# Will this change to a Trainium2 kernel pass its check?

The kernel runs 3 model parts in a row (bertl, olmo1, exaone) on the 8 cores of one Trainium2 chip. It is written with Tile and Bass and kept as a source tree under src/, which a build step joins into one file. The check builds it, runs it in the instruction-level simulator with the race detector on, and compares the outputs with a reference. The source before the change passes.

## The change

~~~diff
--- a/src/bertl/attend.py
+++ b/src/bertl/attend.py
@@ -1,6 +1,7 @@
 from src.bertl.flip import flip, target
 from src.common.base import ACT, ALU, BF, P, X
 from src.common.order import end
+from src.common.warm import fill
 UNITS = [(b, i, h) for b in range(2) for i in range(3) for h in range(2)]
 N = len(UNITS)
 def project(k, w, b, bank):
@@ -32,6 +33,7 @@
                 nc.tensor.wait_ge(out_ve.sem, 1 if u == 0 else 5)
                 nc.tensor.wait_ge(out_ac.sem, 1 if u == 0 else 3)
             e = slice(h * 64, h * 64 + 64)
+            fill(k, sbank[u % 3], 2)
             scored.up(nc.tensor.matmul(sbank[u % 3][:, 0:384], t[f"b_qt{b}"][e, i * P : (i + 1) * P], t[f"b_kt{b}"][e, :], start=True, stop=True))
         def turn(u):
             nc.tensor.wait_ge(scaled.sem, u + 1)
@@ -148,7 +150,7 @@
                 send_mix(0)
         send_mix(1)
         end(ends, made, t["b_wq"], t["b_wk"], t["b_wv"], t["b_xt0"], t["b_xt1"], *(t[f"b_x{i}"] for i in (3, 4, 5)))
-        end(ends, mixed, *(t[f"b_{n}{b}"] for n in ("qt", "kt", "v", "pT") for b in range(2)), t["ident"], t["b_p"])
+        end(ends, mixed, *(t[f"b_{n}{b}"] for n in ("qt", "kt", "v", "pT") for b in range(2)), t["ident"], t["zero"], t["b_p"])
         end(ends, out_ac, t["b_mix"], t["b_bk"], *k.bank)
         end(ends, out_ve, t["b_bq"], t["b_bv"])
         end(ends, by_ve, *k.bank)
--- a/src/bertl/loads.py
+++ b/src/bertl/loads.py
@@ -20,11 +20,11 @@
         at = pid * g.tok + (256 if n == "A" else 0)
         for q in range(g.parts):
             k.nc.sync.dma_start(out=t[f"b_xo{n}"][q * g.tok : (q + 1) * g.tok, :], in_=k.ins["bertl_x"][bass.ds(at, g.tok), q * g.width : (q + 1) * g.width])
+    vectors(k, ROWS[:3])
     k.stream.feed("b_wup", [(t["b_wup"], [(t["b_wup"][:], k.ins["bertl_w_up"][:, :].rearrange("(k p) c -> p k c", p=P))])])
     k.stream.feed("b_wdn", [(t["b_wdn"], [(t["b_wdn"][:], k.ins["bertl_w_down"][:, :].rearrange("(p j) c -> p j c", p=P))])])
-def vectors(k):
-    for r, v in ROWS:
-        for n, g in GROUPS:
-            for dst, src in spread(k.t[f"b_{r}{n}"], k.ins[f"bertl_{v}"], g):
-                k.nc.gpsimd.dma_start(out=dst, in_=src)
+def vectors(k, which):
+    k.stream.feed("b_rows", [(k.t[f"b_{r}{n}"], spread(k.t[f"b_{r}{n}"], k.ins[f"bertl_{v}"], g)) for n, g in GROUPS for r, v in which])
+def third(k):
+    vectors(k, ROWS[3:])
 
--- a/src/common/consts.py
+++ b/src/common/consts.py
@@ -11,6 +11,7 @@
     ("half", 2848, (P, 1), F32),
     ("eps5", 2880, (P, 2), F32),
     ("eps6", 2912, (P, 2), F32),
+    ("zero", 2944, (P, 1), BF),
 ]
 def table(first, last):
     return [(*row, first, last) for row in TABLE]
@@ -22,7 +23,7 @@
             nc.gpsimd.affine_select(t[name][:], t[name][:], pattern=[[-1, P]], compare_op=ALU.not_equal, fill=value, base=-s, channel_multiplier=1)
     def keep(name, pattern, op, value, base=0, mult=1):
         nc.gpsimd.affine_select(t[name][:], t[name][:], pattern=pattern, compare_op=op, fill=value, base=base, channel_multiplier=mult)
-    for name in ("ident", "causal", "swap", "mean2", "mean4", "eye16"):
+    for name in ("zero", "ident", "causal", "swap", "mean2", "mean4", "eye16"):
         fill(name, 0.0)
     fill("ones", 1.0)
     fill("own16", 1.0)
--- a/src/common/stream.py
+++ b/src/common/stream.py
@@ -10,7 +10,7 @@
             done = {}
             with self.k.tc.tile_critical(name=f"{name}{i}", done=done):
                 if gate and not i:
-                    queue.wait_ge(gate.sem, gate.past + gate.n + 1)
+                    queue.wait_ge(gate[0].sem, gate[0].past + gate[0].n + gate[1])
                 for tensor, parts in loads[i : i + RING]:
                     sem = self.sems[self.i % RING]
                     self.i += 1
--- /dev/null
+++ b/src/common/warm.py
@@ -0,0 +1,12 @@
+from src.common.base import P
+from src.common.order import end
+def fill(k, bank, n):
+    zero = k.t["zero"]
+    for _ in range(n):
+        ins = k.nc.tensor.matmul(bank[:], zero[:].to_broadcast([P, P]), zero[:].to_broadcast([P, 512]), start=True, stop=True, skip_group_check=True)
+    return ins
+def bridge(k, bank, n):
+    with k.section("warm") as ends:
+        k.pe[2].up(fill(k, k.bank[bank], n))
+        end(ends, k.pe[2], k.bank[bank], k.t["zero"])
+
--- a/src/olmo1/attend.py
+++ b/src/olmo1/attend.py
@@ -1,5 +1,6 @@
 from src.common.base import ACT, ALU, BF, P, X
 from src.common.order import end
+from src.common.warm import fill
 UNITS = [(h, i) for h in range(2) for i in range(4)]
 N = len(UNITS)
 def run(k):
@@ -19,6 +20,7 @@
             if u >= 3:
                 nc.tensor.wait_ge(exped.sem, u - 2)
             bank, m = sbank[u % 3], width(u)
+            fill(k, bank, 2)
             nc.tensor.matmul(bank[:, 0:m], t[f"o_q{h}"][:, i * P : m], t[f"o_k{h}"][:, 0:m], start=True, stop=False)
             scored.up(nc.tensor.matmul(bank[:, i * P : m], t["ident"][:], t["causal"][:], start=False, stop=True))
         def turn(u):
@@ -90,7 +92,7 @@
             if u == 6:
                 send_mix(0)
         send_mix(1)
-        end(ends, mixed, *(t[f"o_{n}{h}"] for n in "qk" for h in range(2)), t["o_v"], p, pT, t["ident"], t["causal"])
+        end(ends, mixed, *(t[f"o_{n}{h}"] for n in "qk" for h in range(2)), t["o_v"], p, pT, t["ident"], t["causal"], t["zero"])
         for h in range(2):
             end(ends, sent, t[f"o_mix{h}"], mbank[h], at=h + 1)
         end(ends, by_ve, *sbank, *tbank, sm)
--- a/src/olmo1/loads.py
+++ b/src/olmo1/loads.py
@@ -8,8 +8,8 @@
         k.stream.feed("o_cs", [(t[f"o_cs{i}"], [(t[f"o_cs{i}"][:, :, h * 64 : h * 64 + 64], src) for h in range(2)])])
     vecs = [(t["vecs"][16 * i : 16 * i + 16, :], I[n][:].rearrange("(k p) -> k p", p=P)) for i, n in enumerate(("olmo1_g_a", "exaone_g_a2", "exaone_g_m2"))]
     k.stream.feed("vecs", [(t["vecs"], vecs)])
-def projections(k):
-    k.stream.feed("o_raw", [(k.t[f"o_raw{n}"], [(k.t[f"o_raw{n}"][:], k.ins[f"olmo1_w_{n}"][:, :].rearrange("(k p) c -> p k c", p=P))]) for n in "qkv"])
+def projections(k, names):
+    k.stream.feed("o_raw", [(k.t[f"o_raw{n}"], [(k.t[f"o_raw{n}"][:], k.ins[f"olmo1_w_{n}"][:, :].rearrange("(k p) c -> p k c", p=P))]) for n in names])
 def output(k, lo, hi, gate=None):
     wo = k.ins["olmo1_w_o"]
     k.stream.feed(f"o_wo{lo}", [(k.t[f"o_wo{i}"], [(k.t[f"o_wo{i}"][:], wo[i * P : (i + 1) * P, :])]) for i in range(lo, hi)], gate=gate)
--- a/src/schedule.py
+++ b/src/schedule.py
@@ -5,6 +5,7 @@
 from src.common.base import BF
 from src.common.exchange import gather, meeting, scatter
 from src.common.first import Stores, to_first
+from src.common.warm import bridge
 from src.exaone import attend as e_attend, close as e_close, ffn as e_ffn, keys as e_keys, loads as e_loads, out as e_out
 from src.exaone import plan as e_plan, qkv as e_qkv
 from src.olmo1 import attend as o_attend, close as o_close, enter as o_enter, ffn as o_ffn, fold as o_fold, loads as o_loads, out as o_out
@@ -23,13 +24,16 @@
     t = k.t
     b_loads.first(k)
     consts.make(k.nc, t)
-    b_loads.vectors(k)
+    b_loads.second(k)
     o_loads.first(k)
-    b_loads.second(k)
-    o_loads.projections(k)
+    o_loads.projections(k, "qk")
+    b_loads.third(k)
+    o_loads.projections(k, "v")
+    bridge(k, 7, 8)
     b_flip.run(k)
     b_attend.run(k)
     o_tables.run(k)
+    bridge(k, 7, 10)
     with meeting(k, [t["b_got"]]) as m:
         scatter(m, 0, t["b_got"][:], t["b_mix"][:])
     o_fold.run(k, "q")
@@ -40,17 +44,18 @@
             gather(m, i, t[f"b_xg{n}"][:], t[f"b_x1t{n}"][:])
     o_fold.run(k, "k")
     o_fold.run(k, "v")
-    o_loads.output(k, 0, 8, gate=k.pe[0])
-    e_loads.past(k, "k")
+    bridge(k, 7, 16)
+    e_loads.past(k, "k", gate=(k.pe[0], 1))
+    o_loads.output(k, 0, 6)
     b_ffn.up(k, "A")
     with meeting(k, [t[f"b_yg{i}"] for i in range(3)]) as m:
         for i in range(2):
             b_ffn.down(k, "A", 4 * i, 4 * i + 4, t[f"b_yp{i}"])
             scatter(m, i, t[f"b_yg{i}"][:], t[f"b_yp{i}"][:])
         b_ffn.up(k, "B")
+        o_loads.hidden(k, "g", gate=(k.pe[1], 8))
         b_ffn.down(k, "B", 0, 8, t["b_yp2"])
         scatter(m, 2, t["b_yg2"][:], t["b_yp2"][:])
-    o_loads.hidden(k, "g", gate=k.pe[3])
     b_close.run(k, "A", ["b_yg0", "b_yg1"])
     with meeting(k, [t["o_ng"]]) as m:
         o_enter.run(k)
@@ -58,9 +63,10 @@
     b_close.run(k, "B", ["b_yg2"])
     o_enter.residual(k)
     e_keys.run(k)
+    bridge(k, 7, 10)
 def olmo1(k):
     t = k.t
-    o_loads.output(k, 8, 16, gate=k.pe[0])
+    o_loads.output(k, 6, 16, gate=(k.pe[0], 1))
     o_loads.hidden(k, "u")
     o_qkv.run(k)
     y0 = {n: k.nc.dram_tensor(f"y0{n}", [8, 128, g.width], BF) for n, g in GROUPS}
@@ -72,12 +78,14 @@
     with meeting(k, [t["o_got0"], t["o_got1"]]) as m:
         for h in range(2):
             scatter(m, h, t[f"o_got{h}"][:], t[f"o_mix{h}"][:])
+    bridge(k, 7, 12)
     o_out.project(k)
     with meeting(k, [t["o_hgA"], t["o_hgB"]]) as m:
         for i, n in enumerate("AB"):
             o_out.norm(k, n)
             gather(m, i, t[f"o_hg{n}"][:], t[f"o_ht{n}"][:])
-    o_loads.down(k, gate=k.pe[0])
+    bridge(k, 6, 14)
+    o_loads.down(k, gate=(k.pe[0], 1))
     e_loads.attention(k)
     e_loads.past(k, "v")
     o_ffn.gate_up(k, "A", 0, 16)
~~~

## Review

The diff adds a zero tile, moves the b_rows loads, o_loads.output and o_loads.hidden, and adds bridge calls on bank 7 and bank 6. The question for src/schedule.py is where each moved load stands among the stages before the change and which sections surround it.

~~~text
$ cat -n src/schedule.py | sed -n '1,80p'
1	from src.bertl import attend as b_attend, close as b_close, ffn as b_ffn, flip as b_flip, loads as b_loads, out as b_out
2	from src.bertl import plan as b_plan
3	from src.bertl.config import GROUPS
4	from src.common import consts
5	from src.common.base import BF
6	from src.common.exchange import gather, meeting, scatter
7	from src.common.first import Stores, to_first
8	from src.exaone import attend as e_attend, close as e_close, ffn as e_ffn, keys as e_keys, loads as e_loads, out as e_out
9	from src.exaone import plan as e_plan, qkv as e_qkv
10	from src.olmo1 import attend as o_attend, close as o_close, enter as o_enter, ffn as o_ffn, fold as o_fold, loads as o_loads, out as o_out
11	from src.olmo1 import plan as o_plan, qkv as o_qkv, tables as o_tables
12	LIFE = ["start", "b_flip", "b_qkv", "b_attend", "b_out", "b_up", "b_down", "b_close", "o_enter", "e_keys", "o_qkv", "o_attend", "o_out"]
13	LIFE += ["o_ffnA", "o_closeA", "e_qkv", "e_attend", "e_flip", "e_mix", "o_upB", "e_out", "e_norm", "e_ffn", "o_downB", "o_closeB", "e_close", "end"]
14	def place(k, arena):
15	    for table in (consts.table("start", "end"), b_plan.table(), o_plan.table(), e_plan.table()):
16	        arena.place(table, LIFE)
17	def run(k):
18	    k.stores = Stores(k)
19	    bertl(k)
20	    olmo1(k)
21	    group_b(k)
22	def bertl(k):
23	    t = k.t
24	    b_loads.first(k)
25	    consts.make(k.nc, t)
26	    b_loads.vectors(k)
27	    o_loads.first(k)
28	    b_loads.second(k)
29	    o_loads.projections(k)
30	    b_flip.run(k)
31	    b_attend.run(k)
32	    o_tables.run(k)
33	    with meeting(k, [t["b_got"]]) as m:
34	        scatter(m, 0, t["b_got"][:], t["b_mix"][:])
35	    o_fold.run(k, "q")
36	    b_out.project(k)
37	    with meeting(k, [t["b_xgA"], t["b_xgB"]]) as m:
38	        for i, (n, g) in enumerate(GROUPS):
39	            b_out.norm(k, n, g)
40	            gather(m, i, t[f"b_xg{n}"][:], t[f"b_x1t{n}"][:])
41	    o_fold.run(k, "k")
42	    o_fold.run(k, "v")
43	    o_loads.output(k, 0, 8, gate=k.pe[0])
44	    e_loads.past(k, "k")
45	    b_ffn.up(k, "A")
46	    with meeting(k, [t[f"b_yg{i}"] for i in range(3)]) as m:
47	        for i in range(2):
48	            b_ffn.down(k, "A", 4 * i, 4 * i + 4, t[f"b_yp{i}"])
49	            scatter(m, i, t[f"b_yg{i}"][:], t[f"b_yp{i}"][:])
50	        b_ffn.up(k, "B")
51	        b_ffn.down(k, "B", 0, 8, t["b_yp2"])
52	        scatter(m, 2, t["b_yg2"][:], t["b_yp2"][:])
53	    o_loads.hidden(k, "g", gate=k.pe[3])
54	    b_close.run(k, "A", ["b_yg0", "b_yg1"])
55	    with meeting(k, [t["o_ng"]]) as m:
56	        o_enter.run(k)
57	        gather(m, 0, t["o_ng"][:], t["o_nt"][:])
58	    b_close.run(k, "B", ["b_yg2"])
59	    o_enter.residual(k)
60	    e_keys.run(k)
61	def olmo1(k):
62	    t = k.t
63	    o_loads.output(k, 8, 16, gate=k.pe[0])
64	    o_loads.hidden(k, "u")
65	    o_qkv.run(k)
66	    y0 = {n: k.nc.dram_tensor(f"y0{n}", [8, 128, g.width], BF) for n, g in GROUPS}
67	    with meeting(k, list(y0.values()), "first0") as m:
68	        for i, n in enumerate("AB"):
69	            to_first(k, m, i, y0[n][:, :, :], lambda r: [(y0[n][r, :, :], t[f"b_y0{n}"][:])])
70	    o_loads.gain(k)
71	    o_attend.run(k)
72	    with meeting(k, [t["o_got0"], t["o_got1"]]) as m:
73	        for h in range(2):
74	            scatter(m, h, t[f"o_got{h}"][:], t[f"o_mix{h}"][:])
75	    o_out.project(k)
76	    with meeting(k, [t["o_hgA"], t["o_hgB"]]) as m:
77	        for i, n in enumerate("AB"):
78	            o_out.norm(k, n)
79	            gather(m, i, t[f"o_hg{n}"][:], t[f"o_ht{n}"][:])
80	    o_loads.down(k, gate=k.pe[0])
~~~

Lines 43, 53, 63 and 80 of src/schedule.py hold the four gates before the change; o_loads.hidden stood after scatter 2. Because the diff turns a gate into a pair, the question is which functions and callers in src/ carry a gate or k.pe.

~~~text
$ grep -rnE 'gate\b|\.pe\b|_mm\b|class Count|\.past\b|def past|k\.stream\b|o_wg|o_raw' src
src/olmo1/tables.py:5:    pe, ve = k.pe[0], k.ve[0]
src/olmo1/close.py:5:    pe, ve = k.pe[3], k.ve[3]
src/olmo1/plan.py:6:    rows = [(f"o_raw{n}", at * KB, (P, 16, 256), BF, "start", "b_up") for n, at in zip("qkv", (19, 27, 85))]
src/olmo1/plan.py:21:    rows += [(f"o_wg{i}", (35 + 4 * i) * KB, (P, 2, 1024), BF, "b_close", "o_upB") for i in range(8)]
src/olmo1/fold.py:5:    raw, col = t[f"o_raw{n}"], 256 * "qkv".index(n)
src/olmo1/enter.py:7:    ve, pe = k.ve[3], k.pe[3]
src/olmo1/ffn.py:5:    made = {"g": k.pe[0], "u": k.pe[1]}
src/olmo1/ffn.py:40:    made, by_ve, by_ac = k.pe[2], k.ve[1], k.ac[1]
src/olmo1/loads.py:8:        k.stream.feed("o_cs", [(t[f"o_cs{i}"], [(t[f"o_cs{i}"][:, :, h * 64 : h * 64 + 64], src) for h in range(2)])])
src/olmo1/loads.py:10:    k.stream.feed("vecs", [(t["vecs"], vecs)])
src/olmo1/loads.py:12:    k.stream.feed("o_raw", [(k.t[f"o_raw{n}"], [(k.t[f"o_raw{n}"][:], k.ins[f"olmo1_w_{n}"][:, :].rearrange("(k p) c -> p k c", p=P))]) for n in "qkv"])
src/olmo1/loads.py:13:def output(k, lo, hi, gate=None):
src/olmo1/loads.py:15:    k.stream.feed(f"o_wo{lo}", [(k.t[f"o_wo{i}"], [(k.t[f"o_wo{i}"][:], wo[i * P : (i + 1) * P, :])]) for i in range(lo, hi)], gate=gate)
src/olmo1/loads.py:16:def hidden(k, n, gate=None):
src/olmo1/loads.py:17:    src = k.ins["olmo1_w_gate" if n == "g" else "olmo1_w_up"]
src/olmo1/loads.py:18:    k.stream.feed(f"o_w{n}", [(k.t[f"o_w{n}{i}"], [(k.t[f"o_w{n}{i}"][:], src[i * 256 : (i + 1) * 256, :].rearrange("(k p) c -> p k c", p=P))]) for i in range(8)], gate=gate)
src/olmo1/loads.py:20:    k.stream.feed("o_gm", [(k.t["o_gm"], spread(k.t["o_gm"], k.ins["olmo1_g_m"], G))])
src/olmo1/loads.py:21:def down(k, gate=None):
src/olmo1/loads.py:23:    k.stream.feed("o_wd", [(k.t[f"o_wd{j}"], [(k.t[f"o_wd{j}"][:], wd[j * P : (j + 1) * P, :])]) for j in range(8)], gate=gate)
src/olmo1/attend.py:7:    scored, flipped, mixed, _ = k.pe
src/olmo1/attend.py:51:            maxed.up(nc.vector.tensor_reduce(sm[:, u % 4, 0:1], sbank[u % 3][:, 0 : width(u)], X, ALU.max, negate=True))
src/olmo1/qkv.py:7:    made, swapped, valued, _ = k.pe
src/olmo1/out.py:6:    nc, t, made = k.nc, k.t, k.pe[0]
src/olmo1/out.py:21:    ve, pe, kept = k.ve[3], k.pe[3], k.ac[3]
src/main.py:7:COLS = {"bertl": "w_q w_k w_v w_up", "olmo1": "w_q w_k w_v w_gate w_up", "exaone": "w_q w_k w_v w_gate w_up"}
src/main.py:18:        k.stream = Stream(k)
src/bertl/flip.py:11:    flipped, by_ve, by_ac = k.pe[0], k.ve[0], k.ac[0]
src/bertl/close.py:7:    ve, pe = k.ve[3], k.pe[3]
src/bertl/ffn.py:6:    made, done = k.pe[0], k.ac[0]
src/bertl/ffn.py:22:    made, by_ve, by_ac = k.pe[1], k.ve[0], k.ac[1]
src/bertl/loads.py:10:        k.stream.feed("b_first", [(t[n], [(t[n][:], loads[n])]) for n in names], queue)
src/bertl/loads.py:18:    k.stream.feed("b_wo", [(t[f"b_wo{i}"], [(t[f"b_wo{i}"][:], wo[:, 2 * i : 2 * i + 2, :])]) for i in range(4)])
src/bertl/loads.py:23:    k.stream.feed("b_wup", [(t["b_wup"], [(t["b_wup"][:], k.ins["bertl_w_up"][:, :].rearrange("(k p) c -> p k c", p=P))])])
src/bertl/loads.py:24:    k.stream.feed("b_wdn", [(t["b_wdn"], [(t["b_wdn"][:], k.ins["bertl_w_down"][:, :].rearrange("(p j) c -> p j c", p=P))])])
src/bertl/attend.py:17:    scored, flipped, made, mixed = k.pe
src/bertl/attend.py:83:            maxed.up(nc.vector.tensor_reduce(sm[:, u % 4, 0:1], sbank[u % 3][:, 0:384], X, ALU.max, negate=True))
src/bertl/out.py:6:    nc, t, made = k.nc, k.t, k.pe[0]
src/bertl/out.py:21:    ve, pe = k.ve[3], k.pe[3]
src/schedule.py:43:    o_loads.output(k, 0, 8, gate=k.pe[0])
src/schedule.py:44:    e_loads.past(k, "k")
(72 lines in all)
~~~

The grep showed o_wg tiles at (35 + 4 * i) KB in life b_close to o_upB at line 21 of src/olmo1/plan.py, and made = k.pe[1] at line 22 of src/bertl/ffn.py; it was cut at 40 of 72 lines, so the list of gate users is incomplete. Question: where in memory are the olmo1 tiles and their lives?

~~~text
$ cat -n src/olmo1/plan.py | sed -n '1,50p'
1	from src.common.arena import KB
2	from src.common.base import BF, F32, P
3	def wo_life(i):
4	    return "b_qkv" if i < 3 else "b_out" if i < 12 else "b_up"
5	def table():
6	    rows = [(f"o_raw{n}", at * KB, (P, 16, 256), BF, "start", "b_up") for n, at in zip("qkv", (19, 27, 85))]
7	    rows += [("o_wf", 163 * KB, (P, 8, 768), BF, "b_out", "o_qkv"), ("o_fold", 175 * KB, (P, 4, 256), F32, "b_out", "b_up")]
8	    rows += [(f"o_cs{i}", (179 + i) * KB, (P, 4, P), BF, "start", "b_flip") for i in range(2)]
9	    rows += [("vecs", 181 * KB, (48, P), BF, "start", "b_flip"), ("cols", 205 * KB + 512, (P, 48), F32, "b_flip", "end")]
10	    rows += [("o_cst", 193 * KB, (P, 2, 512), BF, "b_flip", "o_qkv")]
11	    rows += [("o_n0", 96 * KB, (P, 512), BF, "b_close", "o_enter"), ("o_nt", 97 * KB, (P, 512), BF, "b_close", "o_enter")]
12	    rows += [("o_ng", 175 * KB, (P, 8, 512), BF, "o_enter", "o_qkv")]
13	    rows += [("o_rope", 183 * KB, (P, 4, 512), BF, "o_qkv", "o_qkv")]
14	    rows += [(f"o_{n}{h}", (187 + 2 * h + i) * KB, (P, 512), BF, "o_qkv", "o_attend") for h in range(2) for i, n in enumerate("qk")]
15	    rows += [("o_v", 191 * KB, (P, 4, 256), BF, "o_qkv", "o_attend")]
16	    rows += [("o_p", 183 * KB, (P, 4, 512), BF, "o_attend", "o_attend"), ("o_pT", 195 * KB, (P, 3, 512), BF, "o_attend", "o_attend")]
17	    rows += [(f"o_mix{h}", (198 + h) * KB, (P, 8, 64), BF, "o_attend", "o_out") for h in range(2)]
18	    rows += [(f"o_got{h}", (200 + h) * KB, (P, 8, 64), BF, "o_attend", "o_out") for h in range(2)]
19	    rows += [("o_sm", 205 * KB + 704, (P, 4, 4), F32, "o_attend", "o_attend"), ("o_st0", 205 * KB + 768, (P, 12), F32, "b_close", "o_enter")]
20	    rows += [(f"o_wo{i}", (99 + 4 * i) * KB, (P, 2048), BF, wo_life(i), "o_out") for i in range(16)]
21	    rows += [(f"o_wg{i}", (35 + 4 * i) * KB, (P, 2, 1024), BF, "b_close", "o_upB") for i in range(8)]
22	    rows += [(f"o_wu{i}", (67 + 4 * i) * KB, (P, 2, 1024), BF, "o_qkv", "o_upB") for i in range(8)]
23	    rows += [(f"o_wd{j}", (99 + 4 * j) * KB, (P, 2048), BF, "o_ffnA", "o_downB") for j in range(8)]
24	    rows += [("o_gm", 175 * KB, (P, 512), BF, "o_attend", "o_out"), ("o_hid", 131 * KB, (P, 8, 256), BF, "o_ffnA", "o_downB")]
25	    rows += [("o_u", 195 * KB, (P, 512), F32, "o_out", "o_out")]
26	    rows += [("o_sg", 163 * KB, (P, 2, 256), BF, "o_ffnA", "o_upB")]
27	    for i, n in enumerate("AB"):
28	        rows += [
29	            (f"o_yd{n}", (202 + i) * KB, (P, 512), BF, "o_enter", "o_out"),
30	            (f"o_x1{n}", (167 + 2 * i) * KB, (P, 512), F32, "o_out", "o_close" + n),
31	            (f"o_h2{n}", (171 + i) * KB, (P, 512), BF, "o_out", "o_out"),
32	            (f"o_ht{n}", (173 + i) * KB, (P, 512), BF, "o_out", "o_ffnA"),
33	            (f"o_hg{n}", (176 + 8 * i) * KB, (P, 8, 512), BF, "o_out", "o_ffnA" if n == "A" else "o_upB"),
34	            (f"o_st{n}", 205 * KB + 832 + 64 * i, (P, 12), F32, "o_out", "o_out"),
35	            (f"o_all{n}", (51 + 8 * i) * KB, (P, 8, 512), BF, "e_out", "end"),
36	            (f"o_y1{n}", (164 + i) * KB, (P, 512), BF, "o_close" + n, "end"),
37	        ]
38	    for i in range(2):
39	        rows += [(f"o_yp{i}", (135 + 4 * i) * KB, (P, 8, 256), BF, "o_ffnA", "o_closeB"), (f"o_yg{i}", (143 + 4 * i) * KB, (P, 8, 256), BF, "o_ffnA", "o_closeB")]
40	    return rows
~~~

The same grep left open which bertl tiles lie from 35 KB to 67 KB while the down stage of group B still runs, which matters because the diff feeds o_wg before that stage. Question: which offsets and lives does src/bertl/plan.py give b_wdn, b_wup and the row tiles?

~~~text
$ cat -n src/bertl/plan.py | sed -n '1,50p'
1	from src.bertl.config import GROUPS, ROWS
2	from src.common.arena import KB
3	from src.common.base import BF, F32, P
4	def table():
5	    rows = [(f"b_x{i}", (99 + 2 * i) * KB, (P, 1024), BF, "start", "b_flip") for i in range(6)]
6	    rows += [(f"b_xt{b}", (111 + 6 * b) * KB, (P, 8, 384), BF, "b_flip", "b_attend") for b in range(2)]
7	    rows += [(f"b_w{n}", (123 + 2 * i) * KB, (P, 8, P), BF, "start", "b_attend") for i, n in enumerate("qkv")]
8	    for b in range(2):
9	        rows += [(f"b_{n}t{b}", 129 * KB + 768 * (2 * i + b), (P, 384), BF, "b_qkv", "b_attend") for i, n in enumerate("qk")]
10	        rows += [(f"b_v{b}", 132 * KB + 768 * b, (P, 3, P), BF, "b_qkv", "b_attend")]
11	        rows += [(f"b_pT{b}", 136 * KB + 512 + 4608 * b, (P, 2, 3, 384), BF, "b_attend", "b_attend")]
12	    rows += [("b_p", 133 * KB + 512, (P, 4, 384), BF, "b_attend", "b_attend"), ("b_sm", 145 * KB + 512, (P, 4, 4), F32, "b_attend", "b_attend")]
13	    rows += [(f"b_wo{i}", (147 + 4 * i) * KB, (P, 2, 1024), BF, "start", "b_out") for i in range(4)]
14	    for i, (n, _) in enumerate(ROWS):
15	        rows += [(f"b_{n}A", (183 + i) * KB, (P, 512), BF, "start", "b_close"), (f"b_{n}B", 189 * KB + 512 * i, (P, 256), BF, "start", "b_close")]
16	    rows += [(f"b_b{n}", 192 * KB + 32 * i, (P, 4 if n == "up" else 1), F32, "start", "b_down") for i, n in enumerate(("q", "k", "up"))]
17	    rows += [("b_bv", 192 * KB + 256, (P, P), BF, "start", "b_attend")]
18	    rows += [("b_mix", 199 * KB + 512, (P, 8, 96), BF, "b_attend", "b_out"), ("b_got", 201 * KB, (P, 8, 96), BF, "b_attend", "b_out")]
19	    rows += [("b_wup", 35 * KB, (P, 8, 512), BF, "start", "b_down"), ("b_wdn", 43 * KB, (P, 4, 1024), BF, "start", "b_down")]
20	    for n, g in GROUPS:
21	        a = n == "A"
22	        size = g.width * 2
23	        rows += [
24	            (f"b_z{n}", (195 if a else 197) * KB, (P, g.width), F32, "b_out", "b_close"),
25	            (f"b_xo{n}", (198 if a else 199) * KB, (P, g.width), BF, "start", "b_out"),
26	            (f"b_xg{n}", (51 if a else 59) * KB, (P, 8, g.width), BF, "b_out", "b_down"),
27	            (f"b_hid{n}", (63 if a else 67) * KB, (P, 4, 8 * g.tok), BF, "b_up", "b_down"),
28	            (f"b_x1{n}", 93 * KB + (0 if a else 1024), (P, g.width), BF, "b_out", "b_close"),
29	            (f"b_x1t{n}", 94 * KB + (512 if a else 1536), (P, g.width), BF, "b_out", "b_up"),
30	            (f"b_st{n}", 98 * KB + (0 if a else 64), (P, 12), F32, "b_out", "b_close"),
31	            (f"b_y0{n}", 204 * KB + (0 if a else 1024), (P, g.width), BF, "b_close", "o_out"),
32	        ]
33	    rows += [(f"b_yp{i}", (69 + 4 * i) * KB, (P, 8, 256), BF, "b_down", "b_close") for i in range(3)]
34	    rows += [(f"b_yg{i}", (81 + 4 * i) * KB, (P, 8, 256), BF, "b_down", "b_close") for i in range(3)]
35	    return rows
~~~

The grep put made = k.pe[1] at line 22 of src/bertl/ffn.py, the semaphore that the new hidden gate names with the count 8. Question: how many increments does b_ffn.down make on k.pe[1], and what does each section end release?

~~~text
$ cat -n src/bertl/ffn.py | sed -n '1,60p'
1	from src.bertl.config import A, B
2	from src.common.base import ACT, P
3	from src.common.order import end
4	def up(k, name):
5	    nc, t, g = k.nc, k.t, A if name == "A" else B
6	    made, done = k.pe[0], k.ac[0]
7	    xg, hid, n = t[f"b_xg{name}"], t[f"b_hid{name}"], 8 * g.tok
8	    with k.section(f"b_up{name}") as ends:
9	        for j in range(4):
10	            bank = k.bank[j]
11	            for kt in range(8):
12	                q, b = divmod(kt, g.width // P)
13	                at = b * P + q * g.tok
14	                ins = nc.tensor.matmul(bank[:, 0:n], t["b_wup"][:, kt, j::4], xg[:, :, at : at + g.tok], start=kt == 0, stop=kt == 7)
15	            made.up(ins)
16	            nc.scalar.wait_ge(made.sem, j + 1)
17	            done.up(nc.scalar.activation(hid[:, j, :], bank[:, 0:n], ACT.Gelu_apprx_tanh, bias=t["b_bup"][:, j : j + 1], scale=1.0))
18	        end(ends, made, xg, t["b_wup"])
19	        end(ends, done, hid, t["b_bup"], *k.bank[0:4])
20	def down(k, name, lo, hi, out):
21	    nc, t, g = k.nc, k.t, A if name == "A" else B
22	    made, by_ve, by_ac = k.pe[1], k.ve[0], k.ac[1]
23	    hid, n = t[f"b_hid{name}"], 8 * g.tok
24	    to = out[:].rearrange("p s (b c) -> p s b c", c=g.tok)
25	    with k.section(f"b_down{name}{lo}") as ends:
26	        for i, c in enumerate(range(lo, hi)):
27	            bank = k.bank[4 + i % 4]
28	            if i >= 4:
29	                nc.tensor.wait_ge(*((by_ve if i % 2 else by_ac).sem, (i - 4) // 2 + 1))
30	            for j in range(4):
31	                ins = nc.tensor.matmul(bank[:, 0:n], t["b_wdn"][:, j, c * P : (c + 1) * P], hid[:, j, :], start=j == 0, stop=j == 3)
32	            made.up(ins)
33	            src = bank[:, 0:n].rearrange("p (s c) -> p s c", s=8)
34	            if i % 2:
35	                nc.vector.wait_ge(made.sem, i + 1)
36	                by_ve.up(nc.vector.tensor_copy(to[:, :, i, :], src))
37	            else:
38	                nc.scalar.wait_ge(made.sem, i + 1)
39	                by_ac.up(nc.scalar.copy(to[:, :, i, :], src))
40	        end(ends, made, t["b_wdn"], hid)
41	        end(ends, by_ve, out, *k.bank[4:8])
42	        end(ends, by_ac, out, *k.bank[4:8])
~~~

The reads showed o_wg2 and o_wg3 at 43 and 47 KB, on b_wdn at 43 KB, while the down stage at line 31 of src/bertl/ffn.py still reads b_wdn after the moved feed; b_down makes 8 k.pe[1] increments for group B by lines 26 and 32. Question: how does Stream.feed order its queue and gate against sections?

~~~text
$ cat -n src/common/stream.py | sed -n '1,40p'
1	RING = 24
2	class Stream:
3	    def __init__(self, k):
4	        self.k, self.i = k, 0
5	        self.sems = [k.tc.alloc_semaphore(f"load{i}") for i in range(RING)]
6	    def feed(self, name, loads, queue=None, gate=None):
7	        nc = self.k.nc
8	        queue = queue or nc.sync
9	        for i in range(0, len(loads), RING):
10	            done = {}
11	            with self.k.tc.tile_critical(name=f"{name}{i}", done=done):
12	                if gate and not i:
13	                    queue.wait_ge(gate.sem, gate.past + gate.n + 1)
14	                for tensor, parts in loads[i : i + RING]:
15	                    sem = self.sems[self.i % RING]
16	                    self.i += 1
17	                    for dst, src in parts:
18	                        queue.dma_start(out=dst, in_=src).then_inc(sem, 16)
19	                    done[sem, 16 * len(parts)] = [tensor[:]]
20	def spread(dst, vec, g):
21	    return [(dst[q * g.tok : (q + 1) * g.tok, :], vec[q * g.width : (q + 1) * g.width].partition_broadcast(g.tok)) for q in range(g.parts)]
~~~

The plan lines leave open what arena.place does with lives and offsets of overlapping tiles. Question: what do the lines of src/common/arena.py do with a tile whose bytes overlap an earlier tile?

~~~text
$ grep -rnE . src/common/arena.py
1:from src.common.base import BF, F32, P
2:KB = 1024
3:SIZE = 206 * KB
4:class Arena:
5:    def __init__(self, k, stack):
6:        self.k, nc = k, k.nc
7:        stack.enter_context(nc.sbuf_tensor("arena", [P, SIZE // 4], F32))
8:        self.base, self.placed = nc.sbuf_base - SIZE, []
9:        k.bank = [nc.alloc_psum_tensor(f"bank{i}", [P, 512], F32) for i in range(8)]
10:    def place(self, table, life):
11:        for name, at, shape, dtype, first, last in table:
12:            size = (2 if dtype == BF else 4) * _product(shape[1:])
13:            a, b = life.index(first), life.index(last)
14:            assert at % 32 == 0 and at + size <= SIZE and a <= b, name
15:            for other, lo, hi, c, d in self.placed:
16:                assert at >= hi or at + size <= lo or a > d or b < c, f"{name} meets {other}"
17:            self.placed.append((name, at, at + size, a, b))
18:            self.k.t[name] = self.k.nc.alloc_sbuf_tensor_at(name, list(shape), dtype, offset=self.base + at)
19:def _product(shape):
20:    n = 1
21:    for s in shape:
22:        n *= s
23:    return n
~~~

The counters past and n are used by the gate in the diff, and up, end and section by the ffn code, but none of their definitions has been printed. Question: where in src/common are up, past, n, end and section defined, and how do they count?

~~~text
$ grep -rnE . src/common/order.py
1:from contextlib import contextmanager
2:class Count:
3:    def __init__(self, tc, name):
4:        self.sem, self.n, self.past = tc.alloc_semaphore(name), 0, 0
5:    def up(self, ins, by=1):
6:        ins.then_inc(self.sem, by)
7:        self.n += by
8:        return self.n
9:class Kit:
10:    def __init__(self, tc, ins, outs):
11:        self.tc, self.nc, self.ins, self.outs = tc, tc.nc, ins, outs
12:        for name, n in (("pe", 4), ("ac", 4), ("ve", 5), ("po", 3)):
13:            setattr(self, name, [Count(tc, f"{name}{i}") for i in range(n)])
14:        self.counts = [*self.pe, *self.ac, *self.ve, *self.po]
15:        self.t = {}
16:    @contextmanager
17:    def section(self, name):
18:        for c in self.counts:
19:            c.past, c.n = c.past + c.n, 0
20:        ends, done = [], {}
21:        with self.tc.tile_critical(name=name, done=done):
22:            yield ends
23:            for c in self.counts:
24:                if c.n:
25:                    done[c.sem, c.n] = []
26:            for c, n, tensors in ends:
27:                done.setdefault((c.sem, n), []).extend(x[:] for x in tensors)
28:def end(ends, count, *tensors, at=None):
29:    ends.append((count, count.n if at is None else at, tensors))
30:def after(engine, count):
31:    engine.wait_ge(count.sem, count.n)
~~~

Arena lines 14 to 18 assert alignment, size and that the lives of tiles on shared bytes do not meet, and place tensors at fixed offsets; Stream lines 12 and 13 add the gate wait on the queue; in order.py Count.up adds to n at line 7, and Kit.section, lines 16 to 27, moves n into past and fills done. None names an order of o_wg2 against b_wdn. Question: where does the library define tile_critical and overlap tracking?

~~~text
$ grep -rnE 'def tile_critical|overlap|def .*critical|class .*Critical|alloc_sbuf_tensor_at' lib/concourse
(library or docs, not printed)
~~~

The printed sources in src/ do not show how Tile orders a critical section against an earlier section that wrote other tensors at the same bytes. Question: what do the docs pages say of tile_critical, its done table and tensors that share an address?

~~~text
$ grep -rnE 'tile_critical|critical section|overlap|same bytes|same address|alloc_sbuf_tensor_at' docs
(library or docs, not printed)
~~~

The grep pointed to docs/trainium-docs/programming-models/02-tile.md, lines 118 to 160, on sections, their done table and tensors placed on shared bytes. Question: does a write to o_wg2 before a read of b_wdn make the later section wait on the load?

~~~text
$ cat -n docs/trainium-docs/programming-models/02-tile.md | sed -n '118,180p'
(library or docs, not printed)
~~~

Line 154 of docs/trainium-docs/programming-models/02-tile.md answers yes: if alloc_sbuf_tensor_at put two tensors on shared bytes under different names, with no SBTensorHandle of one's own, uses of the two are kept in order outside section bodies and at the edges of sections, as if they met in a single tensor. The feed and the down stage are separate sections, so the read of b_wdn waits for o_wg2. Open are refusal by e_loads.past without a gate parameter, an unconverted gate caller, and tiles meeting zero at 2944. Question: what do all gate lines in src show?

~~~text
$ grep -rnE 'gate=|def past|def table|205 \* KB|"eps6"|\("zero"' src
src/olmo1/config.py:2:HEADS, SCALE, EPS = 2, 0.088388348, "eps6"
src/olmo1/plan.py:5:def table():
src/olmo1/plan.py:9:    rows += [("vecs", 181 * KB, (48, P), BF, "start", "b_flip"), ("cols", 205 * KB + 512, (P, 48), F32, "b_flip", "end")]
src/olmo1/plan.py:19:    rows += [("o_sm", 205 * KB + 704, (P, 4, 4), F32, "o_attend", "o_attend"), ("o_st0", 205 * KB + 768, (P, 12), F32, "b_close", "o_enter")]
src/olmo1/plan.py:34:            (f"o_st{n}", 205 * KB + 832 + 64 * i, (P, 12), F32, "o_out", "o_out"),
src/olmo1/enter.py:14:        end(ends, ve, y, n0, t["o_nt"], t["o_st0"], k.bank[2], k.bank[5], t["eps6"])
src/olmo1/loads.py:13:def output(k, lo, hi, gate=None):
src/olmo1/loads.py:15:    k.stream.feed(f"o_wo{lo}", [(k.t[f"o_wo{i}"], [(k.t[f"o_wo{i}"][:], wo[i * P : (i + 1) * P, :])]) for i in range(lo, hi)], gate=gate)
src/olmo1/loads.py:16:def hidden(k, n, gate=None):
src/olmo1/loads.py:18:    k.stream.feed(f"o_w{n}", [(k.t[f"o_w{n}{i}"], [(k.t[f"o_w{n}{i}"][:], src[i * 256 : (i + 1) * 256, :].rearrange("(k p) c -> p k c", p=P))]) for i in range(8)], gate=gate)
src/olmo1/loads.py:21:def down(k, gate=None):
src/olmo1/loads.py:23:    k.stream.feed("o_wd", [(k.t[f"o_wd{j}"], [(k.t[f"o_wd{j}"][:], wd[j * P : (j + 1) * P, :])]) for j in range(8)], gate=gate)
src/olmo1/attend.py:51:            maxed.up(nc.vector.tensor_reduce(sm[:, u % 4, 0:1], sbank[u % 3][:, 0 : width(u)], X, ALU.max, negate=True))
src/olmo1/out.py:30:        end(ends, ve, h2, tmp, t[f"o_ht{name}"], sbank, fbank, t["o_u"], t["o_gm"], t["eps6"])
src/bertl/plan.py:4:def table():
src/bertl/attend.py:83:            maxed.up(nc.vector.tensor_reduce(sm[:, u % 4, 0:1], sbank[u % 3][:, 0:384], X, ALU.max, negate=True))
src/schedule.py:43:    o_loads.output(k, 0, 8, gate=k.pe[0])
src/schedule.py:53:    o_loads.hidden(k, "g", gate=k.pe[3])
src/schedule.py:63:    o_loads.output(k, 8, 16, gate=k.pe[0])
src/schedule.py:80:    o_loads.down(k, gate=k.pe[0])
src/common/stream.py:6:    def feed(self, name, loads, queue=None, gate=None):
src/common/consts.py:13:    ("eps6", 2912, (P, 2), F32),
src/common/consts.py:15:def table(first, last):
src/common/consts.py:31:    for name, eps in (("eps5", 1e-5), ("eps6", 1e-6)):
src/exaone/plan.py:3:def table():
src/exaone/plan.py:14:    rows += [("e_vn", 166 * KB + 544, (16, 64), BF, "e_qkv", "e_mix"), ("e_qT", 205 * KB, (P, 5, 16), BF, "e_attend", "e_attend")]
src/exaone/plan.py:21:    rows += [("e_t", 175 * KB, (P, 256), F32, "e_out", "e_close"), ("e_ss", 205 * KB + 160, (P, 2, 16), F32, "e_out", "e_close")]
src/exaone/loads.py:3:def past(k, n, gate=None):
src/exaone/loads.py:5:    k.stream.feed(f"e_{n}p", [(k.t[f"e_{n}p{i}"], [(k.t[f"e_{n}p{i}"][:].rearrange("p b c e -> p b (c e)"), src[:, 4 * i : 4 * i + 4])]) for i in range(4)], gate=gate)
~~~

The grep answered that src/exaone/loads.py line 3 takes a gate and that the four gate callers of src/schedule.py are all changed by the diff; it did not print every offset table row. A remaining question for this check is whether the moved o_wg feed and b_ffn.down for group B wait on each other.

## Verdict

1. The diff moves o_loads.hidden "g" from line 53 of src/schedule.py, behind the last b_ffn.down, to before b_ffn.down B, with the gate k.pe[1] and 8.
2. src/olmo1/plan.py line 21 puts o_wg2 and o_wg3 at 43 and 47 KB. src/bertl/plan.py line 19 puts b_wdn at 43 KB with 4 * 1024 * 2 bytes, so 43 to 51 KB. The life tables (b_close against b_down) keep the arena assertion silent.
3. Before, the load came later in program order than the last reader of b_wdn, so Tile made it wait for that reader.
4. Now the feed's queue waits for past + n + 8 on k.pe[1] (stream.py line 13). Those 8 increments come from b_ffn.down B, one per column block (ffn.py lines 26 to 32).
5. By 02-tile.md line 154, uses of two tensors that alloc_sbuf_tensor_at put on shared bytes under different names, with no SBTensorHandle of one's own, are kept in order at the edges of sections. The matmul at ffn.py line 31 reads b_wdn later in program order, so it waits for the o_wg2 and o_wg3 loads. Those wait behind the gate for the matmuls: a cycle.
6. Closed: exaone/loads.py line 3 accepts a gate, and the diff leaves none of the four old gate callers with a bare count. Open: banks 7 and 6 in the bridges, sbank columns under fill, e_kp offsets and rows near 2944, which were not read. The cycle weighs most.

Forecast: deadlock.

## The check

~~~text
tile_stack_bertl_olmo1_exaone.py: 39 modules, 1511 lines
E   concourse.bass_interp.DeadlockException: Deadlock detected!
Core 3 deadlocked waiting for Sem102 (pe1), sem=20 is_ge 22 in I-8798
Core 3 deadlocked waiting for Sem102 (pe1), sem=20 is_ge 28 in I-8785
Core 3 deadlocked waiting for Sem102 (pe1), sem=20 is_ge 21 in I-8797
Core 3 deadlocked waiting for Sem138 (load21), sem=32 is_ge 48 in I-8796
Core 3 deadlocked waiting for Sem106 (ac1), sem=10 is_ge 14 in I-8806
(cores stuck: [0, 1, 2, 3, 4, 5, 6, 7]; every core's waits and its program are in check.log)
1 failed
~~~

## Finding the cause

The message names pe1 at 20, with one wait for 28, and another wait for load21 at 48, which fits the gate and a matmul waiting on the load. Question: which engine and section does check.log give for instructions I-8785, I-8796, I-8797, I-8798 and I-8806?

~~~text
$ grep -rnE 'I-(8785|8796|8797|8798|8806)\b|load21|b_downB|Core 0 deadlocked' check.log
18: Core 3 deadlocked waiting for Sem102 (pe1), sem=20 is_ge 22 in instruction I-8798
19: Core 3 deadlocked waiting for Sem102 (pe1), sem=20 is_ge 28 in instruction I-8785
20: Core 3 deadlocked waiting for Sem102 (pe1), sem=20 is_ge 21 in instruction I-8797
21: Core 3 deadlocked waiting for Sem138 (load21), sem=32 is_ge 48 in instruction I-8796
22: Core 3 deadlocked waiting for Sem106 (ac1), sem=10 is_ge 14 in instruction I-8806
89: I-1408:  SP DMACopy no_sync_deps=[I-8785] wait:S[pe0]>=27 out=[dt.bfloat16@timed_kernel/o_wg0_216_set:[[2048, 128], [1024, 2], [1, 1024]]] in=[dt.bfloat16@olmo1_w_gate_set:[[1024, 128], [131072, 2], [1, 1024]]] queue=qSPDynamicHW mode=Copy oob_is_err=True cce_op=AluOpType.bypass single_packet=False ant_dge_precooke
91: I-8786:  SP EventSemaphore wait:S[load21]>=32  layer=timed_kernel
92: I-1410:  SP DMACopy no_sync_deps=[I-1409] wait:S[pe1]>=20 out=[dt.bfloat16@timed_kernel/o_wg2_218_set:[[2048, 128], [1024, 2], [1, 1024]]] in=[dt.bfloat16@olmo1_w_gate_set+524288:[[1024, 128], [131072, 2], [1, 1024]]] queue=qSPDynamicHW mode=Copy oob_is_err=True cce_op=AluOpType.bypass single_packet=False ant_dge_p
104: I-7583:  SP br target=tile_context_88_test_tile_stack_bertl_olmo1_exaone_after_critical_1424_b_downB0  layer=timed_kernel
105: critical_1424_b_downB0_inner:
114: I-1431: ACT TensorCopy no_sync_deps=[I-8797] wait:S[ac1]>=10 out=[dt.bfloat16@timed_kernel/b_yp2_169_set:[[2048, 128], [256, 8], [1, 32]]] in=[dt.float32@bank4_set:[[512, 128], [1, 256]]]  update:S[ac1]++1 layer=timed_kernel
121: I-1437: DVE TensorCopy no_sync_deps=[I-8798] wait:S[ac1]>=10 out=[dt.bfloat16@timed_kernel/b_yp2_169_set+32:[[2048, 128], [256, 8], [1, 32]]] in=[dt.float32@bank5_set:[[512, 128], [1, 256]]]  update:S[ve0]++1 layer=timed_kernel
152: I-5469:  PE br no_sync_deps=[I-1475] target=tile_context_88_test_tile_stack_bertl_olmo1_exaone_after_critical_1424_b_downB0  layer=timed_kernel
153: I-5470: ACT br no_sync_deps=[I-1470] target=tile_context_88_test_tile_stack_bertl_olmo1_exaone_after_critical_1424_b_downB0  layer=timed_kernel
154: I-5471: DVE br no_sync_deps=[I-1477] target=tile_context_88_test_tile_stack_bertl_olmo1_exaone_after_critical_1424_b_downB0  layer=timed_kernel
155: tile_context_88_test_tile_stack_bertl_olmo1_exaone_after_critical_1424_b_downB0:
252: I-8817:  PL EventSemaphore wait:S[pe0]>=17 wait:S[load21]>=32  layer=timed_kernel
715: I-8884:  SP EventSemaphore wait:S[pe2]>=15 wait:S[load21]>=48  layer=timed_kernel
716: I-2303:  SP DMACopy wait:S[Pool_88]>=21 out=[dt.bfloat16@timed_kernel/o_gm_240_set:[[512, 32], [1, 512]]] in=[dt.bfloat16@olmo1_g_m_set:[[0, 32], [1, 512]]] queue=qSPDynamicHW mode=Copy oob_is_err=True cce_op=AluOpType.bypass single_packet=False ant_dge_precooked=True  update:S[load21]+=16 layer=timed_kernel
[cut]
~~~

The same message leaves open how the meeting around b_ffn.down B orders the moved feed against the scatters. Question: what do the lines of src/common/exchange.py show of meeting and scatter?

~~~text
$ grep -rnE . src/common/exchange.py
1:from contextlib import contextmanager
2:from src.common.base import GROUP
3:@contextmanager
4:def meeting(k, recvs, stream=None):
5:    with k.tc.collective(replica_groups=GROUP, shared_outs=[r[:] for r in recvs], sems=len(recvs), stream=stream) as cc:
6:        yield cc
7:def scatter(cc, i, recv, send):
8:    n = cc.remote_dma_broadcast_einops(recv, send, remote_sem=cc.sems[i], rearrange="R p S f -> S p R f")
9:    cc.wait_inc(cc.sems[i], n, acquire=[recv])
10:def gather(cc, i, recv, send):
11:    n = cc.remote_dma_broadcast_einops(recv, send, remote_sem=cc.sems[i], repeat="R p f -> S p R f")
12:    cc.wait_inc(cc.sems[i], n, acquire=[recv])
13:def gather_dram(cc, i, recv, send):
14:    n = cc.remote_dma_broadcast_einops(recv, send, remote_sem=cc.sems[i], repeat="R p f -> S R p f")
15:    cc.wait_inc(cc.sems[i], n, acquire=[recv])
~~~

The deadlock names pe1 as the gate's semaphore, and a gate that stands after b_ffn.down B would count past those 8 increments if the offset stayed 8. Question: which gate lines does src/schedule.py now hold?

~~~text
$ grep -rnE 'gate|b_ffn|scatter\(m|bridge' src/schedule.py
1:from src.bertl import attend as b_attend, close as b_close, ffn as b_ffn, flip as b_flip, loads as b_loads, out as b_out
8:from src.common.warm import bridge
32:    bridge(k, 7, 8)
36:    bridge(k, 7, 10)
38:        scatter(m, 0, t["b_got"][:], t["b_mix"][:])
47:    bridge(k, 7, 16)
48:    e_loads.past(k, "k", gate=(k.pe[0], 1))
50:    b_ffn.up(k, "A")
53:            b_ffn.down(k, "A", 4 * i, 4 * i + 4, t[f"b_yp{i}"])
54:            scatter(m, i, t[f"b_yg{i}"][:], t[f"b_yp{i}"][:])
55:        b_ffn.up(k, "B")
56:        o_loads.hidden(k, "g", gate=(k.pe[1], 8))
57:        b_ffn.down(k, "B", 0, 8, t["b_yp2"])
58:        scatter(m, 2, t["b_yg2"][:], t["b_yp2"][:])
66:    bridge(k, 7, 10)
69:    o_loads.output(k, 6, 16, gate=(k.pe[0], 1))
80:            scatter(m, h, t[f"o_got{h}"][:], t[f"o_mix{h}"][:])
81:    bridge(k, 7, 12)
87:    bridge(k, 6, 14)
88:    o_loads.down(k, gate=(k.pe[0], 1))
91:    o_ffn.gate_up(k, "A", 0, 16)
97:            scatter(m, c, t[f"o_yg{c}"][:], t[f"o_yp{c}"][:])
118:    o_ffn.gate_up(k, "B", 0, 2)
123:    o_ffn.gate_up(k, "B", 2, 5)
125:    o_ffn.gate_up(k, "B", 5, 8)
127:    o_ffn.gate_up(k, "B", 8, 9)
129:    e_loads.tiles(k, "e_wg", "exaone_w_gate")
130:    o_ffn.gate_up(k, "B", 9, 12)
134:    o_ffn.gate_up(k, "B", 12, 13)
138:    o_ffn.gate_up(k, "B", 13, 16)
149:        scatter(m, 0, t["o_yg0"][:], t["o_yp0"][:])
159:        scatter(m, 0, t["o_yg1"][:], t["o_yp1"][:])
~~~

In check.log I-8785 holds SP for pe1 at 28 ahead of the o_wg0 copy, and I-8796 holds PE for load21 at 48. exchange.py shows no order that needs the feed before b_ffn.down B. Question for this run: does the kernel pass with the feed behind that stage?

Line 56 of src/schedule.py feeds o_wg before b_ffn.down B at line 57, with a gate of past + n + 8 on k.pe[1]. In check.log I-8785 on SP waits for pe1 at 28 while it stands at 20; the 8 missing increments are those of b_ffn.down B (src/bertl/ffn.py, line 32). In that stage I-8796 on PE waits for load21 at 48, likely one of the loads of o_wg2 and o_wg3, because these tiles lie on b_wdn (src/olmo1/plan.py line 21, src/bertl/plan.py line 19) and Tile orders the later read of b_wdn behind the earlier write. Behind the stage, past + n already includes its 8 increments, so an offset of 0 waits for these and no later ones.

~~~diff
--- a/src/schedule.py
+++ b/src/schedule.py
@@ -53,8 +53,8 @@
             b_ffn.down(k, "A", 4 * i, 4 * i + 4, t[f"b_yp{i}"])
             scatter(m, i, t[f"b_yg{i}"][:], t[f"b_yp{i}"][:])
         b_ffn.up(k, "B")
-        o_loads.hidden(k, "g", gate=(k.pe[1], 8))
         b_ffn.down(k, "B", 0, 8, t["b_yp2"])
+        o_loads.hidden(k, "g", gate=(k.pe[1], 0))
         scatter(m, 2, t["b_yg2"][:], t["b_yp2"][:])
     b_close.run(k, "A", ["b_yg0", "b_yg1"])
     with meeting(k, [t["o_ng"]]) as m:
~~~

The gate then waits for pe1 at 28, which b_ffn.down B reaches without the loads, so the cycle is gone and the run likely passes; the bridges and the fill of the score banks remain unread and could still raise another fault.

~~~text
tile_stack_bertl_olmo1_exaone.py: 39 modules, 1511 lines
Relative error of output 0 in the simulator: 3.488e-03
Relative error of output 1 in the simulator: 6.120e-03
Relative error of output 2 in the simulator: 9.058e-03
1 passed
~~~

The fix was run again with one part left out at a time (lines of the changed kernel):
- src/schedule.py:56: needed; without it: E   concourse.bass_interp.DeadlockException: Deadlock detected!
- src/schedule.py:58: needed; without it: E   concourse.bass_interp.WorkerFailure: Worker process crashed during simulation: 1 (exit code 1), 3 (exit code 1), 5 (exit code 1), 6 (exit code 1), 7 (exit code 1)

## Why

The changed src/schedule.py fed o_wg before b_ffn.down B, gated on all eight of that stage's k.pe[1] increments. In check.log I-8785, ahead of the o_wg0 copy on SP, waits for pe1 at 28 while it stands at 20; I-8796 waits for load21 at 48 while it stands at 32. The tiles o_wg2 and o_wg3 lie on b_wdn, which the stage reads; that load21 belongs to o_wg2 is likely. With the feed behind the stage and offset 0 the check passed; leaving out the part at line 56 brought a deadlock back. In these runs the o_wg feed, gated on increments of b_ffn.down B, hung ahead of that stage, which reads b_wdn on the same bytes; behind the stage it held, as it did with its k.pe[3] gate in the source before the change.

Read before the verdict: src/schedule.py:1-80, src/olmo1/plan.py:1-50, src/bertl/plan.py:1-50, src/bertl/ffn.py:1-60, src/common/stream.py:1-40, docs/trainium-docs/programming-models/02-tile.md:118-180.
